# Will this change to a Trainium2 kernel pass its check?

The kernel runs 3 model parts in a row (nemotron, olmoe, olmo) on the 8 cores of one Trainium2 chip. It is written with Tile and Bass and kept as a source tree under src/, which a build step joins into one file. The check builds it, runs it in the instruction-level simulator with the race detector on, and compares the outputs with a reference. The source before the change passes.

## The change

~~~diff
--- a/src/olmoe/overflow.py
+++ b/src/olmoe/overflow.py
@@ -14,12 +14,12 @@
     count = lambda e: L.nc.values_load(L.top_count[0:1, e : e + 1], engines=engines, min_val=0, max_val=T)
     return [count(e) for e in range(XC + 1)]
 def hidden_overflow(L):
-    with L.tc.If(L.counts[XC] > CAP):
+    with L.tc.If(L.counts[XC] > 8):
         hT, gate = tokens_without_slot(L)
         tile = L.sb.over_work.tile
         work = tile([T, F], F32, "over_act"), tile([T, F], BF16, "over_hid"), tile([128, 4, T], BF16, "over_hidT")
         for e, team in enumerate(L.over_team):
-            with L.tc.If(L.counts[e] > CAP):
+            with L.tc.If(L.counts[e] > 8):
                 one_expert(L, e, hT, gate[:, e : e + 1], team, work)
 def tokens_without_slot(L):
     nc, tile = L.nc, L.sb.over.tile
@@ -28,7 +28,7 @@
     in_banks(L, "over", hT[:], 4, columns, F32, times_gain(L, L.gm, 4))
     gate, own = tile([T, XC], F32, "over_gate"), slice(XC * TEAM, None)
     nc.vector.scalar_tensor_tensor(
-        out=gate[:], in0=L.slot[:, own], scalar=float(CAP), in1=L.gates[:, own], op0=ALU.is_ge, op1=ALU.mult
+        out=gate[:], in0=L.slot[:, own], scalar=8.0, in1=L.gates[:, own], op0=ALU.is_ge, op1=ALU.mult
     )
     times(nc, gate[:], gate[:], L.rstd2[:])
     return hT, gate
@@ -47,9 +47,9 @@
     nc.scalar.copy(out=L.own.place_in_team(team, 1, TEAM), in_=src.unsqueeze(1))
     L.xchg.to_team(team, src, TEAM)
 def down_overflow(L, counts, add, otherwise):
-    with L.tc.If(counts[XC] > CAP) as over:
+    with L.tc.If(counts[XC] > 8) as over:
         for e, team in enumerate(L.over_team):
-            with L.tc.If(counts[e] > CAP):
+            with L.tc.If(counts[e] > 8):
                 for r in range(TEAM):
                     for i, w in enumerate(L.w["w_down"][XC * r + e]):
                         add(team[:, r, i * T : (i + 1) * T], w)
--- a/src/olmoe/prepare.py
+++ b/src/olmoe/prepare.py
@@ -29,6 +29,7 @@
     nc.gpsimd.iota(
         L.iota[:], pattern=[[1, CAP]], base=0, channel_multiplier=0, allow_small_or_imprecise_dtypes=True
     )
+    nc.gpsimd.memset(L.iota[:, 8:], 1000.0)
     L.causal = const([128, 128], F32, "causal")
     fill_causal(nc, L.causal, [[-1, 128]], NEG)
     L.rowsel = const([128, TR, STEP], BF16, "rowsel")
~~~

## Review

The change lowers the overflow threshold from CAP to 8 in src/olmoe/overflow.py and sets L.iota columns from 8 on to 1000.0 in src/olmoe/prepare.py. Which lines of src/ name CAP, iota, slot or the counts?

~~~text
$ grep -rnE '\bCAP\b|iota|\.slot\b|top_count|\.counts\b|\bcounts\b' src
src/common/collect.py:17:        sem, own = self.slot(), self.slot() if local else None
src/common/collect.py:36:        sems = [self.slot() for _ in groups]
src/common/collect.py:51:        sem = self.slot()
src/common/exchange.py:30:        sem = self.slot()
src/olmoe/down.py:3:from src.olmoe.config import CAP, DT, T, TEAM, XC, XT
src/olmoe/down.py:11:    counts = load_counts(L, (ENG.PE,))
src/olmoe/down.py:13:    down_overflow(L, counts, lambda lhsT, rhs: add_to(L, ps_y, lhsT, rhs), lambda: keep_warm(L, WARM_ON))
src/olmoe/down.py:33:    rows, dn = slice(0, CAP * (XC - 1)), dns[r % 2]
src/olmoe/down.py:41:    nc, s, tile = L.nc, slice(CAP * (XC - 1), CAP * XC), L.sb.last.tile
src/olmoe/down.py:56:    s = slice(CAP * x, CAP * (x + 1))
src/olmoe/down.py:58:        ps[s, :], lhsT=L.hid_all[:, r, 128 * i + CAP * x : 128 * i + CAP * (x + 1)],
src/olmoe/experts.py:6:from src.olmoe.config import CAP, D, DT, F, T, TEAM, XC
src/olmoe/experts.py:27:    L.hT = [L.sb.early.tile([128, 4, XC * CAP], BF16, f"hT{n}") for n in range(4)]
src/olmoe/experts.py:51:            s, split = slice(CAP * e, CAP * (e + 1)), n == 1 and e == XC - 1
src/olmoe/experts.py:65:    most, last = slice(0, CAP * (XC - 1)), slice(CAP * (XC - 1), CAP * XC)
src/olmoe/routing.py:4:from src.olmoe.config import CAP, T, TEAM, X, XC, XT
src/olmoe/routing.py:20:    slot = L.slot = const([T, n], F32, "slot")
src/olmoe/routing.py:23:    take = L.take_all = work([T, n, CAP], BF16, "take")
src/olmoe/routing.py:25:        out=take[:], in0=bcast_mid(slot[:], CAP), in1=bcast_lead(L.iota[:], n), op=ALU.is_equal
src/olmoe/routing.py:27:    L.take = const([T, XC * CAP], BF16, "take_own")
src/olmoe/routing.py:28:    L.take_f = const([T, XC * CAP], F32, "take_f")
src/olmoe/routing.py:46:    L.top_count = L.sb.const.tile([1, XC + 1], mybir.dt.int32, "top_count")
src/olmoe/routing.py:48:    nc.vector.tensor_reduce(out=L.top_count[:, 0:XC], in_=by_place, axis=AXIS.X, op=ALU.max)
src/olmoe/routing.py:49:    nc.vector.tensor_reduce(out=L.top_count[:, XC:], in_=count[:], axis=AXIS.X, op=ALU.max)
src/olmoe/routing.py:60:        p = slice(e * CAP, (e + 1) * CAP)
src/olmoe/config.py:14:CAP = 32
src/olmoe/overflow.py:5:from src.olmoe.config import CAP, F, KT, T, TEAM, XC
src/olmoe/overflow.py:14:    count = lambda e: L.nc.values_load(L.top_count[0:1, e : e + 1], engines=engines, min_val=0, max_val=T)
src/olmoe/overflow.py:17:    with L.tc.If(L.counts[XC] > CAP):
src/olmoe/overflow.py:22:            with L.tc.If(L.counts[e] > CAP):
src/olmoe/overflow.py:31:        out=gate[:], in0=L.slot[:, own], scalar=float(CAP), in1=L.gates[:, own], op0=ALU.is_ge, op1=ALU.mult
src/olmoe/overflow.py:49:def down_overflow(L, counts, add, otherwise):
src/olmoe/overflow.py:50:    with L.tc.If(counts[XC] > CAP) as over:
src/olmoe/overflow.py:52:            with L.tc.If(counts[e] > CAP):
src/olmoe/rows.py:23:    L.counts = load_counts(L)
src/olmoe/prepare.py:5:from src.olmoe.config import CAP, DC, EPS, KT, NEG, STEP, TR
src/olmoe/prepare.py:28:    L.iota = const([128, CAP], F32, "iota")
src/olmoe/prepare.py:29:    nc.gpsimd.iota(
src/olmoe/prepare.py:30:        L.iota[:], pattern=[[1, CAP]], base=0, channel_multiplier=0, allow_small_or_imprecise_dtypes=True
~~~

The grep listed CAP = 32 at src/olmoe/config.py:14 and one use of L.iota, in src/olmoe/routing.py:25. How does routing.py build slot, take and the counts?

~~~text
$ cat -n src/olmoe/routing.py | sed -n '1,80p'
1	from concourse import mybir
2	from src.common.base import ALU, AXIS, BF16, F32, bcast_lead, bcast_mid
3	from src.common.pe import by_dve, in_banks, spread_rows, transposed
4	from src.olmoe.config import CAP, T, TEAM, X, XC, XT
5	def spread_gates(L):
6	    nc = L.nc
7	    ps = L.ps("gates", [T, X])
8	    spread_rows(nc, ps[:], L.rows["gates"][:].rearrange("a (j x) -> a j x", j=8), L.spread)
9	    every = L.sb.work.tile([T, X], F32, "gates_all")
10	    nc.vector.tensor_copy(out=every[:], in_=ps[:])
11	    L.gates = L.sb.const.tile([T, XT + XC], F32, "gates")
12	    nc.scalar.copy(out=L.gates[:, 0:XT], in_=L.own.part_of_team(every, XT, TEAM))
13	    nc.scalar.copy(out=L.gates[:, XT:], in_=L.own.part(every, XC))
14	def assign_slots(L):
15	    nc, n, work, const = L.nc, XT + XC, L.sb.work.tile, L.sb.const.tile
16	    mask = work([T, n], BF16, "mask")
17	    nc.vector.tensor_scalar(out=mask[:], in0=L.gates[:], scalar1=0.0, scalar2=None, op0=ALU.not_equal)
18	    ps = L.ps("slot", [T, n])
19	    nc.tensor.matmul(ps[:], lhsT=L.before[:], rhs=mask[:], start=True, stop=True)
20	    slot = L.slot = const([T, n], F32, "slot")
21	    nc.vector.scalar_tensor_tensor(out=slot[:], in0=ps[:], scalar=1.0, in1=mask[:], op0=ALU.add, op1=ALU.mult)
22	    nc.vector.tensor_scalar(out=slot[:], in0=slot[:], scalar1=-1.0, scalar2=None, op0=ALU.add)
23	    take = L.take_all = work([T, n, CAP], BF16, "take")
24	    nc.vector.tensor_tensor(
25	        out=take[:], in0=bcast_mid(slot[:], CAP), in1=bcast_lead(L.iota[:], n), op=ALU.is_equal
26	    )
27	    L.take = const([T, XC * CAP], BF16, "take_own")
28	    L.take_f = const([T, XC * CAP], F32, "take_f")
29	    for out in (L.take, L.take_f):
30	        nc.vector.tensor_copy(out=out[:], in_=take[:, XT:].rearrange("p x s -> p (x s)"))
31	def slots_on_partitions(L):
32	    L.put = L.sb.const.tile([128, TEAM, T], BF16, "put")
33	    flat = L.take_all[:].rearrange("p x s -> p (x s)")
34	    blocks = [flat[:, r * 128 : (r + 1) * 128] for r in range(TEAM)]
35	    in_banks(L, "put", L.put[:], TEAM, transposed(L, blocks), BF16, by_dve(L))
36	def count_tokens(L):
37	    nc, gates, work = L.nc, L.rows["gates"], L.sb.work.tile
38	    mask = work([16, 8 * X], BF16, "count_mask")
39	    nc.vector.tensor_scalar(out=mask[:], in0=gates[:], scalar1=0.0, scalar2=None, op0=ALU.not_equal)
40	    ps = L.ps("count", [1, 8 * X])
41	    nc.tensor.matmul(ps[:], lhsT=L.c.ones[0:16, 0:1], rhs=mask[:], start=True, stop=True)
42	    count = work([1, X], F32, "count")
43	    nc.vector.tensor_reduce(
44	        out=count[:], in_=ps[:].rearrange("o (j x) -> o x j", j=8), axis=AXIS.X, op=ALU.add
45	    )
46	    L.top_count = L.sb.const.tile([1, XC + 1], mybir.dt.int32, "top_count")
47	    by_place = count[:].rearrange("o (r e) -> o e r", e=XC)
48	    nc.vector.tensor_reduce(out=L.top_count[:, 0:XC], in_=by_place, axis=AXIS.X, op=ALU.max)
49	    nc.vector.tensor_reduce(out=L.top_count[:, XC:], in_=count[:], axis=AXIS.X, op=ALU.max)
50	def slot_scales(L):
51	    nc, const = L.nc, L.sb.const.tile
52	    cols = const([T, XC + 1], F32, "slot_cols")
53	    nc.vector.tensor_copy(out=cols[:, 0:XC], in_=L.gates[:, XT:])
54	    nc.vector.tensor_copy(out=cols[:, XC : XC + 1], in_=L.rstd2[:])
55	    ps = L.ps("scales", [128, XC + 1])
56	    nc.tensor.matmul(ps[:], lhsT=L.take_f[:], rhs=cols[:], start=True, stop=True)
57	    L.r_slot, L.gr_slot = (const([128, 1], F32, name) for name in ("r_slot", "gr_slot"))
58	    nc.vector.tensor_copy(out=L.r_slot[:], in_=ps[:, XC : XC + 1])
59	    for e in range(XC):
60	        p = slice(e * CAP, (e + 1) * CAP)
61	        nc.vector.tensor_tensor(out=L.gr_slot[p], in0=ps[p, e : e + 1], in1=L.r_slot[p], op=ALU.mult)
~~~

The grep showed the overflow branches at src/olmoe/overflow.py:17, 22, 50 and 52. What does the whole file do inside those branches, and which tiles and pools does it write?

~~~text
$ cat -n src/olmoe/overflow.py | sed -n '1,80p'
1	from src.common.activations import gated, silu
2	from src.common.base import ALU, BF16, ENG, F32
3	from src.common.norms import times
4	from src.common.pe import accumulate, by_dve, in_banks, times_gain, transposed
5	from src.olmoe.config import CAP, F, KT, T, TEAM, XC
6	from src.olmoe.experts import feature_columns
7	ALL = (ENG.Pool, ENG.Activation, ENG.PE, ENG.DVE, ENG.SP)
8	TRANSFERS = XC
9	def make_room(L):
10	    areas = (L.sb.over_team_01, L.sb.over_team_01, L.sb.over_team_2, L.sb.over_team_3)
11	    L.over_team = [area.tile([128, TEAM, 4 * T], BF16, f"over_team{e}") for e, area in enumerate(areas)]
12	    return L.over_team
13	def load_counts(L, engines=ALL):
14	    count = lambda e: L.nc.values_load(L.top_count[0:1, e : e + 1], engines=engines, min_val=0, max_val=T)
15	    return [count(e) for e in range(XC + 1)]
16	def hidden_overflow(L):
17	    with L.tc.If(L.counts[XC] > CAP):
18	        hT, gate = tokens_without_slot(L)
19	        tile = L.sb.over_work.tile
20	        work = tile([T, F], F32, "over_act"), tile([T, F], BF16, "over_hid"), tile([128, 4, T], BF16, "over_hidT")
21	        for e, team in enumerate(L.over_team):
22	            with L.tc.If(L.counts[e] > CAP):
23	                one_expert(L, e, hT, gate[:, e : e + 1], team, work)
24	def tokens_without_slot(L):
25	    nc, tile = L.nc, L.sb.over.tile
26	    hT = tile([128, KT, T], BF16, "over_hT")
27	    columns = lambda ps, k: accumulate(nc, ps, [(feature_columns(L, k), L.c.ident[:])])
28	    in_banks(L, "over", hT[:], 4, columns, F32, times_gain(L, L.gm, 4))
29	    gate, own = tile([T, XC], F32, "over_gate"), slice(XC * TEAM, None)
30	    nc.vector.scalar_tensor_tensor(
31	        out=gate[:], in0=L.slot[:, own], scalar=float(CAP), in1=L.gates[:, own], op0=ALU.is_ge, op1=ALU.mult
32	    )
33	    times(nc, gate[:], gate[:], L.rstd2[:])
34	    return hT, gate
35	def one_expert(L, e, hT, gate, team, work):
36	    nc, (act, hid, hidT) = L.nc, work
37	    names = ("w_gate", "w_up")
38	    ps = {name: L.ps("over", [T, F]) for name in names}
39	    for c in range(2):
40	        for name in names:
41	            pairs = ((hT[:, 8 * c + j], L.w[name, e, c][j]) for j in range(8))
42	            accumulate(nc, ps[name][:], pairs, start=c == 0, stop=c == 1)
43	    silu(nc, act[:], ps["w_gate"][:], scale=L.rstd2[:])
44	    gated(nc, hid[:], ps["w_up"][:], act[:], scale=gate)
45	    in_banks(L, "over", hidT[:], 4, transposed(L, [hid[:, i::4] for i in range(4)]), BF16, by_dve(L))
46	    src = hidT[:].rearrange("p k t -> p (k t)")
47	    nc.scalar.copy(out=L.own.place_in_team(team, 1, TEAM), in_=src.unsqueeze(1))
48	    L.xchg.to_team(team, src, TEAM)
49	def down_overflow(L, counts, add, otherwise):
50	    with L.tc.If(counts[XC] > CAP) as over:
51	        for e, team in enumerate(L.over_team):
52	            with L.tc.If(counts[e] > CAP):
53	                for r in range(TEAM):
54	                    for i, w in enumerate(L.w["w_down"][XC * r + e]):
55	                        add(team[:, r, i * T : (i + 1) * T], w)
56	    with over.Else():
57	        otherwise()
~~~

src/olmoe/overflow.py uses the areas over, over_work, over_team_01, over_team_2 and over_team_3, and calls to make_room and hidden_overflow come from elsewhere. Where are these areas placed, and who calls those functions?

~~~text
$ grep -rnE 'over_|make_room|hidden_overflow|"over"|TRANSFERS|over=|hid_all' src
src/nemotron/down.py:6:TRANSFERS = 3
src/nemotron/down.py:7:def make_room(L):
src/nemotron/finish.py:5:TRANSFERS = 4
src/schedule.py:29:from src.olmoe.overflow import TRANSFERS as OVERFLOW_TRANSFERS
src/schedule.py:30:from src.olmoe.overflow import hidden_overflow
src/schedule.py:31:from src.olmoe.overflow import make_room as make_overflow_room
src/schedule.py:61:    with n.xchg.block("sum", (*n_down.make_room(n), e.x), n_down.TRANSFERS + n_finish.TRANSFERS):
src/schedule.py:67:    with e.xchg.block("rows", e_attend.make_room(e), e_attend.TRANSFERS):
src/schedule.py:75:    room = (*make_overflow_room(e), *e_finish.make_room(e), *o_qkv.make_early_room(o))
src/schedule.py:76:    with e.xchg.block("hidden", room, OVERFLOW_TRANSFERS + e_finish.TRANSFERS + 1):
src/schedule.py:78:        hidden_overflow(e)
src/schedule.py:97:    with o.xchg.block("olmo", o_qkv.make_room(o), o_project.TRANSFERS):
src/schedule.py:107:    room = (*o_finish.make_room(o), *e_finish.make_late_room(e))
src/schedule.py:108:    with o.xchg.block("last", room, o_finish.TRANSFERS + e_finish.COLLECTIONS):
src/olmoe/down.py:43:    transpose = transposed(L, [L.hid_all[:, TEAM - 1, 128 * i + s.start : 128 * (i + 1)] for i in range(4)])
src/olmoe/down.py:58:        ps[s, :], lhsT=L.hid_all[:, r, 128 * i + CAP * x : 128 * i + CAP * (x + 1)],
src/olmoe/experts.py:76:    L.nc.scalar.copy(out=L.own.place_in_team(L.hid_all, 1, TEAM), in_=src.unsqueeze(1))
src/olmoe/experts.py:77:    L.xchg.to_team(L.hid_all, src, TEAM)
src/olmoe/overflow.py:8:TRANSFERS = XC
src/olmoe/overflow.py:9:def make_room(L):
src/olmoe/overflow.py:10:    areas = (L.sb.over_team_01, L.sb.over_team_01, L.sb.over_team_2, L.sb.over_team_3)
src/olmoe/overflow.py:11:    L.over_team = [area.tile([128, TEAM, 4 * T], BF16, f"over_team{e}") for e, area in enumerate(areas)]
src/olmoe/overflow.py:12:    return L.over_team
src/olmoe/overflow.py:16:def hidden_overflow(L):
src/olmoe/overflow.py:19:        tile = L.sb.over_work.tile
src/olmoe/overflow.py:20:        work = tile([T, F], F32, "over_act"), tile([T, F], BF16, "over_hid"), tile([128, 4, T], BF16, "over_hidT")
src/olmoe/overflow.py:21:        for e, team in enumerate(L.over_team):
src/olmoe/overflow.py:26:    hT = tile([128, KT, T], BF16, "over_hT")
src/olmoe/overflow.py:28:    in_banks(L, "over", hT[:], 4, columns, F32, times_gain(L, L.gm, 4))
src/olmoe/overflow.py:29:    gate, own = tile([T, XC], F32, "over_gate"), slice(XC * TEAM, None)
src/olmoe/overflow.py:38:    ps = {name: L.ps("over", [T, F]) for name in names}
src/olmoe/overflow.py:45:    in_banks(L, "over", hidT[:], 4, transposed(L, [hid[:, i::4] for i in range(4)]), BF16, by_dve(L))
src/olmoe/overflow.py:51:        for e, team in enumerate(L.over_team):
src/olmoe/plan.py:19:    "hid_all": Span(SIDE + 16 * KIB, 4 * KIB, "e.gather", "e.down"),
src/olmoe/plan.py:27:    "over": Span(R4 + 4096, 5120, "e.gather", "e.gather"),
src/olmoe/plan.py:28:    "over_work": Span(R6, 5984, "e.gather", "e.gather"),
src/olmoe/plan.py:29:    "over_team_01": Span(SIDE, 8 * KIB, "e.gather", "e.down"),
src/olmoe/plan.py:30:    "over_team_2": Span(SIDE + 20 * KIB, 4 * KIB, "e.gather", "e.down"),
src/olmoe/plan.py:31:    "over_team_3": Span(R3 + 1024, 4096, "e.gather", "e.down"),
src/olmoe/plan.py:42:    "over": (2, 3, 4),
(50 lines in all)
~~~

The first grep showed slot semaphores at src/common/collect.py:17, 36 and 51. How does each collective, to_team among them, wait on and raise its semaphore?

~~~text
$ cat -n src/common/collect.py | sed -n '1,80p'
1	import concourse.bass as bass
2	from src.common.base import N_CORES
3	from src.common.routes import PORTS, arms, engines_between, port_rows, route_to
4	def _dst(arm, rank, ap, sem):
5	    pid, rid, _ = route_to(arm, rank)
6	    return bass.Dst(ap, rid=rid, pnc=pid, write_sem=sem.sem)
7	def _rows_by_engine(reach, first):
8	    moves = []
9	    for engine in range(PORTS):
10	        if reach >> engine & 1:
11	            ports = (engine,) if reach == 0xFFFF else (engine, engine ^ 4)
12	            rows = [p for port in ports for p in port_rows(port) if p.start >= first]
13	            moves += [(engine, rows)] if rows else []
14	    return moves
15	class PointToPoint:
16	    def collect(self, pieces, whole, engines=0xFFFF, in_place=False, local=False):
17	        sem, own = self.slot(), self.slot() if local else None
18	        masks = [engines_between(r, 0) & engines for r in range(N_CORES)]
19	        if in_place:
20	            masks[0] = 0
21	        for arm, rank in arms(self.tc):
22	            pid, rid, _ = route_to(arm, 0)
23	            for place, src in pieces if masks[rank] else ():
24	                self.cc.remote_dma(
25	                    place(rank), src, remote_sem=sem, local_sem=own, pid=pid, routing_id=rid,
26	                    dma_engine_mask=masks[rank],
27	                )
28	            if rank == 0:
29	                self.cc.wait_inc(sem, len(pieces) * sum(m.bit_count() for m in masks), acquire=[whole])
30	            if local and masks[rank]:
31	                self.cc.wait_inc(
32	                    own, len(pieces) * masks[rank].bit_count(), acquire_for_writing=[src for _, src in pieces],
33	                    block_collective=True,
34	                )
35	    def collect_by_ports(self, place, src, groups, first=0):
36	        sems = [self.slot() for _ in groups]
37	        for arm, rank in arms(self.tc):
38	            for sem, ranks in zip(sems, groups):
39	                if rank and rank in ranks:
40	                    self._send_by_ports(arm, 0, place(rank), src, sem, first)
41	                elif not rank:
42	                    total = sum(len(_rows_by_engine(engines_between(r, 0), first)) for r in ranks)
43	                    self.cc.wait_inc(sem, total, acquire=[place(r)[:] for r in ranks])
44	    def _send_by_ports(self, arm, rank, out, in_, sem, first):
45	        transfers = []
46	        for engine, rows in _rows_by_engine(route_to(arm, rank)[2], first):
47	            pieces = [([in_[p]], [_dst(arm, rank, out[p], sem)]) for p in rows]
48	            transfers.append(bass.RemoteDMATransfer(dma_engine_mask=1 << engine, pieces=pieces))
49	        self.cc.remote_dma_fused(transfers)
50	    def to_team(self, out, src, size):
51	        sem = self.slot()
52	        for arm, rank in arms(self.tc):
53	            me, pieces = rank % size, [[] for _ in range(PORTS)]
54	            for port in range(PORTS):
55	                for n in range(1, size):
56	                    m = (n + me) % size
57	                    for p in port_rows(port):
58	                        pieces[port].append(([src[p]], [_dst(arm, rank - me + m, out[p, me], sem)]))
59	            self.cc.remote_dma_fused(
60	                [bass.RemoteDMATransfer(dma_engine_mask=1 << e, pieces=rows) for e, rows in enumerate(pieces)]
61	            )
62	            self.cc.wait_inc(sem, PORTS * (size - 1), acquire=[out[:]])
~~~

The earlier lines did not show how gates reach the kernel or how many tokens choose one expert. Which lines of reference.py make the routing and the inputs?

~~~text
$ grep -rnE 'top_k|gate|random|seed|def |rtol|atol|tol' reference.py
3:2. One OLMoE-style layer on a 128-token prompt: 32 small experts, 4 chosen for each token; the gate weights are an input.
10:def _draw(key, shape, scale, shift):
11:    return (shift + scale * jax.random.normal(key, shape, jnp.float32)).astype(jnp.bfloat16)
13:def _angles(first, count, width, base):
17:def _gates(key, tokens, experts, picks):
18:    logits = jax.random.normal(key, (tokens, experts), jnp.float32)
22:def setup_inputs():
23:    ks = jax.random.split(jax.random.key(0), 40)
24:    return {'nemotron_x': _draw(ks[0], (192, 3072), 1.0, 0.0), 'nemotron_g_a': _draw(ks[1], (3072,), 0.1, 1.0), 'nemotron_b_a': _draw(ks[2], (3072,), 0.1, 0.0), 'nemotron_w_q': _draw(ks[3], (3072, 3072), 0.023455, 0.0), 'nemotron_w_k': _draw(ks[4], (3072, 1024), 0.023455, 0.0), 'nemotron_w_v': _draw(ks[5], (3072, 10
26:def _ln(v, gain, bias, eps):
30:def _turn_nemotron(v, cos, sin):
35:def _rms(v, gain, eps):
38:def _turn_olmoe(v, cos, sin):
43:def _turn_olmo(v, cos, sin):
48:def _nemotron(x, g_a, b_a, w_q, w_k, w_v, w_o, g_m, b_m, w_up, w_down, cos, sin):
69:def _olmoe(x, g_a, w_q, w_k, w_v, g_qn, g_kn, w_o, g_m, w_gate, w_up, w_down, cos, sin, gates):
70:    x, g_a, w_q, w_k, w_v, g_qn, g_kn, w_o, g_m, w_gate, w_up, w_down, cos, sin, gates = (a.astype(jnp.float32) for a in (x, g_a, w_q, w_k, w_v, g_qn, g_kn, w_o, g_m, w_gate, w_up, w_down, cos, sin, gates))
86:    hid = jax.nn.silu(jnp.einsum('td,xdf->xtf', h, w_gate)) * jnp.einsum('td,xdf->xtf', h, w_up)
87:    y = jnp.einsum('tx,xtd->td', gates, jnp.einsum('xtf,xfd->xtd', hid, w_down))
91:def _olmo(x, w_q, w_k, w_v, g_qn, g_kn, k_past, v_past, w_o, g_a2, w_gate, w_up, w_down, g_m2, cos, sin):
92:    x, w_q, w_k, w_v, g_qn, g_kn, k_past, v_past, w_o, g_a2, w_gate, w_up, w_down, g_m2, cos, sin = (a.astype(jnp.float32) for a in (x, w_q, w_k, w_v, g_qn, g_kn, k_past, v_past, w_o, g_a2, w_gate, w_up, w_down, g_m2, cos, sin))
107:    hid = jax.nn.silu(x @ w_gate) * (x @ w_up)
113:def reference(nemotron_x, nemotron_g_a, nemotron_b_a, nemotron_w_q, nemotron_w_k, nemotron_w_v, nemotron_w_o, nemotron_g_m, nemotron_b_m, nemotron_w_up, nemotron_w_down, nemotron_cos, nemotron_sin, olmoe_g_a, olmoe_w_q, olmoe_w_k, olmoe_w_v, olmoe_g_qn, olmoe_g_kn, olmoe_w_o, olmoe_g_m, olmoe_w_gate, olmoe_w_up, ol
115:    y1 = _olmoe(y0[:128, :2048], olmoe_g_a, olmoe_w_q, olmoe_w_k, olmoe_w_v, olmoe_g_qn, olmoe_g_kn, olmoe_w_o, olmoe_g_m, olmoe_w_gate, olmoe_w_up, olmoe_w_down, olmoe_cos, olmoe_sin, olmoe_gates)
116:    y2 = _olmo(y1[:48, :2048], olmo_w_q, olmo_w_k, olmo_w_v, olmo_g_qn, olmo_g_kn, olmo_k_past, olmo_v_past, olmo_w_o, olmo_g_a2, olmo_w_gate, olmo_w_up, olmo_w_down, olmo_g_m2, olmo_cos, olmo_sin)
~~~

reference.py:3 has 4 of 32 experts chosen for 128 tokens, 16 tokens an expert on average. The grep for the areas showed the spans of over, over_work and the three team areas in src/olmoe/plan.py:27-31 and the banks at line 42. Which other OLMoE tiles share those bytes and banks, and in which phases?

~~~text
$ cat -n src/olmoe/plan.py | sed -n '1,70p'
1	from src.common.arena import LOW, MID, R1, R2, R3, R4, R5, R6, SIDE, Span
2	from src.common.base import KIB
3	AREAS = {
4	    "w_qkv": Span(SIDE, 24 * KIB, "n.down", "e.attend"),
5	    "w_o": Span(MID + 24 * KIB, 8 * KIB, "n.finish", "e.rows"),
6	    "half_0": Span(LOW, 64 * KIB, "n.down", "e.gather"),
7	    "gate_1": Span(MID, 24 * KIB, "e.rows", "e.expand"),
8	    "gate_1_last": Span(MID + 24 * KIB, 8 * KIB, "e.share", "e.expand"),
9	    "up_1": Span(MID + 32 * KIB, 32 * KIB, "e.share", "e.expand"),
10	    "w_down": Span(LOW, 64 * KIB, "e.expand", "e.down"),
11	    "x": Span(R4, 4096, "n.down", "e.share"),
12	    "x_work": Span(MID, 8 * KIB, "e.attend", "e.attend"),
13	    "work": Span(MID + 32 * KIB, 32 * KIB, "e.attend", "e.rows"),
14	    "part": Span(R2 + 8 * KIB, 4096, "e.rows", "e.rows"),
15	    "x2_rows": Span(R1, 4096, "e.share", "e.share"),
16	    "shared": Span(R3, 1024, "e.attend", "e.gather"),
17	    "parts": Span(R3 + 1024, 4096, "e.attend", "e.share"),
18	    "x2": Span(R3 + 5120, 4096, "e.attend", "e.gather"),
19	    "hid_all": Span(SIDE + 16 * KIB, 4 * KIB, "e.gather", "e.down"),
20	    "full": Span(LOW + 48 * KIB, 8 * KIB, "o.mlp", "o.finish"),
21	    "junk": Span(R4, 4096, "e.gather", "e.gather"),
22	    "early": Span(R2, 6 * KIB, "e.gather", "e.expand"),
23	    "late": Span(R2 + 6176, 4 * KIB, "e.gather", "e.finish"),
24	    "y": Span(R2 + 11 * KIB, 1024, "e.down", "o.finish"),
25	    "last": Span(R1, 2 * KIB, "e.down", "e.down"),
26	    "out": Span(R1, 4096, "o.finish", "o.finish"),
27	    "over": Span(R4 + 4096, 5120, "e.gather", "e.gather"),
28	    "over_work": Span(R6, 5984, "e.gather", "e.gather"),
29	    "over_team_01": Span(SIDE, 8 * KIB, "e.gather", "e.down"),
30	    "over_team_2": Span(SIDE + 20 * KIB, 4 * KIB, "e.gather", "e.down"),
31	    "over_team_3": Span(R3 + 1024, 4096, "e.gather", "e.down"),
32	    "rows": Span(R4 + 4096, 5120, "n.up", "e.rows"),
33	    "make": Span(R6, 5984, "n.up", "e.rows"),
34	    "const": Span(R5, 5632, "n.up", "e.finish"),
35	}
36	ATTENTION = ("ga", "xT", "g", "r", "st", "qkT", "s", "rn", "pT", "m")
37	ROWS = ("part", "gates", "gm", "slot", "put", "count", "x2")
38	EXPERTS = ("scales", "hidT", "last_rows", "by_token", "dn")
39	BANKS = {
40	    "warm": 7,
41	    "qk": 5, "v": 6, "turns": (0, 1, 2, 3, 4), **dict.fromkeys(ATTENTION + ROWS, "turns"),
42	    "over": (2, 3, 4),
43	    "gather": (1, 2, 3, 4), "gate": 0, "up": 5, "last": (6, 1),
44	    "tail": (2, 3, 4, 0, 1), **dict.fromkeys(EXPERTS, "tail"), "y": (5, 6),
45	}
~~~

The spans share bytes with other areas: over with rows, over_work with make, over_team_01 and over_team_2 with w_qkv, over_team_3 with parts, but those areas end in e.rows, e.attend or e.share and the overflow areas begin in e.gather. Open hazard: to_team in src/common/collect.py:50-62 sends nothing to oneself, and the source over_hidT is rewritten by the next expert. Where does the library define remote_dma_fused and wait_inc?

~~~text
$ grep -rnE 'def remote_dma_fused|def wait_inc|entry_for_body_only|def remote_dma\b|acquire_for_writing|def collective|last_trigger' lib/concourse
(library or docs, not printed)
~~~

The grep pointed to lib/concourse/tile.py, around lines 629 to 678, for the contract on the sources of a remote transfer. What does that passage say about a writer of a source such as over_hidT after its send?

~~~text
$ cat -n lib/concourse/tile.py | sed -n '615,694p'
(library or docs, not printed)
~~~

The grep pointed to lib/concourse/tile.py:1141 for remote_dma_fused. What does the fused send register for its sources and how is its own completion counted?

~~~text
$ cat -n lib/concourse/tile.py | sed -n '1108,1187p'
(library or docs, not printed)
~~~

lib/concourse/tile.py showed that a send without a local semaphore is tracked, so a rewrite of over_hidT waits on its completion. For the spans, src/olmoe/plan.py:1 imports Span from src/common/arena.py. How does an area begin and end there, and how are two tiles of over_team_01 placed?

~~~text
$ cat -n src/common/arena.py | sed -n '1,80p'
1	from collections import Counter
2	from contextlib import contextmanager
3	from itertools import combinations
4	from types import SimpleNamespace
5	from typing import NamedTuple
6	from src.common.base import BF16, F32, KIB, bytes_of
7	from src.common.stages import STAGES
8	SBUF_BYTES = 212832
9	BANK_BYTES = 2 * KIB
10	LOW = 0
11	MID = 64 * KIB
12	SIDE = 128 * KIB
13	R0 = 160 * KIB
14	R1 = R0 + 2560
15	R2 = R1 + 4096
16	R3 = R2 + 12288
17	R4 = R3 + 9216
18	R5 = R4 + 9216
19	R6 = R5 + 5632
20	class Span(NamedTuple):
21	    at: int
22	    size: int
23	    first: str
24	    last: str
25	    def holds(self, stage):
26	        return STAGES.index(self.first) <= STAGES.index(stage) <= STAGES.index(self.last)
27	    def meets(self, other):
28	        bytes_meet = self.at < other.at + other.size and other.at < self.at + self.size
29	        return bytes_meet and (self.holds(other.first) or other.holds(self.first))
30	class Area:
31	    def __init__(self, arena, name, span):
32	        self.arena, self.name, self.span, self.next = arena, name, span, 0
33	    def tile(self, shape, dtype, name, at=None):
34	        start = self.next if at is None else at
35	        end = start + bytes_of(shape, dtype)
36	        self.next = max(self.next, end)
37	        assert end <= self.span.size, f"{self.name}: {name} ends {end - self.span.size} bytes too late"
38	        assert self.span.holds(self.arena.now), f"{self.name} is not there in {self.arena.now}"
39	        return self.arena.sbuf.tile(shape, dtype, name=name, offset=self.span.at + start)
40	    def slots(self, n, shape, dtype, name):
41	        for turn in range(1 << 30):
42	            yield self.tile(shape, dtype, name, at=turn % n * bytes_of(shape, dtype))
43	class Banks:
44	    def __init__(self, arena, plan):
45	        self.arena, self.plan, self.turns = arena, plan, Counter()
46	        for name in plan:
47	            assert isinstance(plan[name], int) or self._ring(name), f"{name} has no banks"
48	    def _ring(self, name):
49	        while isinstance(self.plan[name], str):
50	            name = self.plan[name]
51	        return name
52	    def __call__(self, name, shape=None, dtype=F32):
53	        ring = self._ring(name)
54	        bank = self.plan[ring]
55	        if not isinstance(bank, int):
56	            bank = bank[self.turns[ring] % len(bank)]
57	            self.turns[ring] += 1
58	        shape = shape or [128, BANK_BYTES // (2 if dtype == BF16 else 4)]
59	        return self.arena.psum.tile(shape, dtype, name=f"ps_{name}", offset=BANK_BYTES * bank)
60	class Arena:
61	    def __init__(self, sbuf, psum, plans):
62	        self.sbuf, self.psum, self.plans, self.now = sbuf, psum, plans, STAGES[0]
63	        spans = {f"{layer}.{name}": span for layer, plan in plans.items() for name, span in plan.items()}
64	        for name, span in spans.items():
65	            assert span.at % 32 == 0 and span.at + span.size <= SBUF_BYTES, f"{name} is outside SBUF"
66	        for (a, one), (b, other) in combinations(spans.items(), 2):
67	            assert not one.meets(other), f"{a} and {b} share bytes in one stage"
68	    def enter(self, stage):
69	        assert STAGES.index(stage) >= STAGES.index(self.now), f"{stage} comes before {self.now}"
70	        self.now = stage
71	    def areas(self, layer):
72	        return SimpleNamespace(**{k: Area(self, f"{layer}.{k}", span) for k, span in self.plans[layer].items()})
73	@contextmanager
74	def open_arena(tc, plans):
75	    with tc.tile_pool(name="sbuf", bufs=1) as sbuf, tc.psum_pool(name="psum", bufs=1) as psum:
76	        yield Arena(sbuf, psum, plans)
~~~

src/common/arena.py:66-67 refuses shared bytes in one stage. The docstring at lib/concourse/tile.py:655-663 names, among the places where Bacc resets the descriptor rings, a tc.If arm that sends: the reset comes ahead of whichever send is earliest there. tc.SwitchCoreId adds none of its own. So the tc.If arm around each call of one_expert has one. Where do the libraries order such a reset against sends still in flight?

~~~text
$ grep -rnE 'REBASE.*(wait|drain|flight|outstanding|open)|(wait|drain|flight|outstanding).*REBASE' lib/concourse
(library or docs, not printed)
~~~

The grep for a reset ordered against sends in flight showed only two docstring lines, so that point stays open. Does the changed kernel pass?

## Verdict

1. The change lowers the slot limit from 32 to 8. iota columns 8 to 31 become 1000.0, and slots stay below T = 128, so take (routing.py:25) matches slots 0 to 7 alone. Both count tests and the gate's is_ge use 8, so each token takes one path for each of its experts.
2. reference.py picks 4 of 32 experts for 128 tokens: 16 an expert on average. The overflow likely runs now for all four places, and likely did not before.
3. Branch agreement: top_count is a maximum over all experts of a place (routing.py:47-49), so cores whose gates agree branch alike. Four sends match TRANSFERS = XC. No deadlock.
4. Memory: arena.py:37 refuses a tile that runs past its area, and 66-67 refuse shared bytes within one stage. Overflow banks 2, 3, 4 miss gate 0, up 5 and last 6, 1.
5. over_hidT is rewritten for each expert after to_team. Without local_sem Tile assigns a completion semaphore (tile.py:1158, 632-636), so the rewrite waits.
6. Values: empty slots give zero columns and zero put rows.
7. Still open, and weighing most: a ring reset in a branch against sends in flight was not traced to its code. It likely waits.

Forecast: passes.

## The check

~~~text
tile_stack_nemotron_olmoe_olmo.py: 49 modules, 2629 lines
Relative error of output 0 in the simulator: 6.282e-03
Relative error of output 1 in the simulator: 7.236e-03
Relative error of output 2 in the simulator: 8.836e-03
1 passed
~~~

## What the pass rests on

The check passed with relative errors of 6.282e-03, 7.236e-03 and 8.836e-03. The printed result does not show which condition matters most. The count test before a place's send (src/olmoe/overflow.py:22) and the one before its read (line 52) are alike after the change. What happens when the sending test alone keeps CAP?

The test of counts[e] in hidden_overflow guards the writing of each over_team tile, and the same test in down_overflow guards its reading by the PE. Both use 8 here. If the sending test goes back to CAP = 32, a place whose fullest expert has 9 to 32 tokens gets no over_team tile written, neither by the scalar copy nor by to_team, while down_overflow still multiplies from it. The join pads an arm that announces fewer arrivals on a slot up to the largest count, so likely no wait stops the PE, and the simulator should report a bad read of bytes never written through that tile.

~~~diff
--- a/src/olmoe/overflow.py
+++ b/src/olmoe/overflow.py
@@ -19,7 +19,7 @@
         tile = L.sb.over_work.tile
         work = tile([T, F], F32, "over_act"), tile([T, F], BF16, "over_hid"), tile([128, 4, T], BF16, "over_hidT")
         for e, team in enumerate(L.over_team):
-            with L.tc.If(L.counts[e] > 8):
+            with L.tc.If(L.counts[e] > CAP):
                 one_expert(L, e, hT, gate[:, e : e + 1], team, work)
 def tokens_without_slot(L):
     nc, tile = L.nc, L.sb.over.tile
~~~

The build should succeed and the run should end in a bad read: a PE matmul in down_overflow likely reads an over_team tile whose bytes are uninitialized or were last written through another tensor. No deadlock should be reported.

~~~text
tile_stack_nemotron_olmoe_olmo.py: 49 modules, 2629 lines
E   concourse.bass_interp.WorkerFailure: Worker process crashed during simulation: 1 (exit code 1), 2 (exit code 1), 3 (exit code 1), 4 (exit code 1), 5 (exit code 1), 6 (exit code 1), 7 (exit code 1), 8 (exit code 1)
E   Worker 1 raised RuntimeError: Attempt to read data for sbuf tensor over_team0_3598 (id: 236) accessed memory that's potentially conflicting with
E     - w_q_0_1976 (debug: Some(OpDebugInfo(OpDebugInfoData { op_name: None, tensorizer_id: None, filename: Some("tile_stack_nemotron_olmoe_olmo.py"), lineno: Some(85), bass_funcname: Some("common_arena__Area.tile"), kernel_name: Some("test_tile_stack_nemotron_olmoe_olmo:timed_kernel"), 
E    [len(self.mem_ids) = 404]
E   caused by RuntimeError: in instruction I-10875: OpDebugInfo(OpDebugInfoData { op_name: None, tensorizer_id: None, filename: Some("tile_stack_nemotron_olmoe_olmo.py"), lineno: Some(661), bass_funcname: Some("common_pe__accumulate"), kernel_name: Some("test_tile_stack_nemotron_olmoe_olmo:timed_kernel"), 
E   (The other workers' errors are in this exception's `raised`, and on stderr.)
1 failed
~~~

## Why

In src/olmoe/overflow.py the change lowers the count tests of hidden_overflow and down_overflow together from CAP to 8, so where the PE reads a place's over_team tile, one_expert's scalar copy and to_team have filled it. The changed kernel passed. With the sending test on counts[e] alone put back to CAP, worker 1 stopped in accumulate: its read of over_team0 met bytes last written through w_q_0. The runs do not isolate the 8 in the gate's is_ge, the 1000.0 in iota, the order of over_hidT's rewrites behind the sends or a ring reset. In these runs the kernel held where the branch that fills over_team and the branch that reads it tested the same count against the same limit, and failed where the filling branch alone had the higher limit.

Read before the verdict: src/olmoe/routing.py:1-80, src/olmoe/overflow.py:1-80, src/common/collect.py:1-80, src/olmoe/plan.py:1-70, lib/concourse/tile.py:615-694, lib/concourse/tile.py:1108-1187, src/common/arena.py:1-80.
